# Will this change to a Trainium2 kernel pass its check?

The kernel runs 3 model parts in a row (glmedge, zamba, falcon3) on the 8 cores of one Trainium2 chip. It is written with Tile and Bass and kept as a source tree under src/, which a build step joins into one file. The check builds it, runs it in the instruction-level simulator with the race detector on, and compares the outputs with a reference. The source before the change passes.

## The change

~~~diff
--- a/src/common/residual.py
+++ b/src/common/residual.py
@@ -9,13 +9,15 @@
 def partial_sums(k):
     k.partials += 1
     return k.arena.tile(PARTIAL, [P, CORES, OWN + 2], BF16, "partial", k.partials)
-def add_parts(k, parts):
-    add, count = k.nc.vector.tensor_tensor, CORES
-    while count > 2:
-        count //= 2
-        add(parts[:, :count, :OWN], parts[:, :count, :OWN], parts[:, count : 2 * count, :OWN], ALU.add)
+def add_parts(k, parts, on_pe=True):
+    if on_pe:
+        bank = k.arena.single("parts")
+        for r in range(CORES):
+            k.nc.tensor.matmul(bank[:, :OWN], k.consts.ident[:], parts[:, r, :OWN], start=r == 0, stop=r == CORES - 1)
+        return bank[:, :OWN]
     total = k.arena.tile(TOTAL, [P, OWN], F32, "total")
-    add(total[:], parts[:, 0, :OWN], parts[:, 1, :OWN], ALU.add)
+    for r in range(1, CORES):
+        k.nc.gpsimd.tensor_tensor(total[:], total[:] if r > 1 else parts[:, 0, :OWN], parts[:, r, :OWN], ALU.add)
     return total[:]
 def send_turned(k, i, x, gain):
     nc = k.nc
--- a/src/falcon3/chain.py
+++ b/src/falcon3/chain.py
@@ -5,7 +5,7 @@
 from src.falcon3.qkv import operand, project
 from src.falcon3.rope import rotate, to_dimensions
 from src.falcon3.scores import attend
-def decode(k, f, x3, after):
+def decode(k, f, x3):
     rows, squares = pick_rows(k, f, x3)
     yield 1500
     send_rows(k, f, rows, squares)
@@ -27,8 +27,6 @@
     mixed = mix(k, f, probs_t, p_new, v_new)
     yield 1000
     k.stream.need("falcon3 out")
-    while not after():
-        yield 200
     project_out(k, f, mixed)
     yield k.exchange.left("falcon3") + 2500
     finish(k, f, x3)
--- a/src/glmedge/finish.py
+++ b/src/glmedge/finish.py
@@ -1,13 +1,14 @@
 from src.common.residual import X2, add_parts, send_turned
 from src.common.types import ALU, BF16, OWN, P, TILES
 def finish(k, g, i):
-    yield k.exchange.left(("a", i)) + (1000, 1000, 3000)[i]
-    total = add_parts(k, k.exchange.a[i][:])
+    yield k.exchange.left(("a", i)) + (2000, 1000, 8000)[i]
+    total = add_parts(k, k.exchange.a[i][:], on_pe=i != 1)
+    yield 4500 if i == 1 else 0
     if i == 0:
         g.all_x2 = k.arena.tile(X2, [P, TILES, OWN], BF16, "x2")
     x2 = g.x2[i] = g.all_x2[:, i, :]
     k.nc.vector.tensor_tensor(x2, total, g.x1[i][:], ALU.add)
-    yield 4000
+    yield (1500, 5500, 2500)[i]
     send_turned(k, i, x2, k.vectors.own("g_a_zamba"))
     if i == TILES - 1:
         yield k.exchange.left(("b", i)) + 3000
--- a/src/schedule.py
+++ b/src/schedule.py
@@ -50,7 +50,6 @@
     loom.weave(mlp.gate_up(k, g, 0, (0, 1)), second)
     z.load_weights()
     loom.until(lambda: last.done and second.done, second, last)
-    z.load_states()
     z.make_constants()
     f.make_constants()
     sides, keys_0 = [], Side(keys.turn_keys(k, f, 0), 8000)
@@ -76,13 +75,15 @@
             sides.append(factor)
         if i < 2:
             loom.weave(mlp.gate_up(k, g, i + 1, (1,)), keys_0, *sides)
+        if i == 0:
+            z.load_states()
     return sides
 def finished(k, g, z, i):
     end = glmedge_finish.finish(k, g, i)
     while i not in g.x2:
         yield next(end)
     after = next(end, 0)
-    yield k.exchange.left(("b", i)) + (1000, 4000, 4000)[i]
+    yield k.exchange.left(("b", i)) + (1000, 2500, 5000)[i]
     yield from inproj.factors(k, z, i)
     if after:
         yield 1000
@@ -96,10 +97,11 @@
         while 0 not in z.x3:
             yield next(end)
         ends.append(Side(end, 8000))
+        yield 1000
         while not turned.done:
             yield 500
         falcon3_rope.spread_zero(k, f)
-        yield from falcon3_chain.decode(k, f, z.x3[0], lambda: z.sent == 3)
+        yield from falcon3_chain.decode(k, f, z.x3[0])
     for i in range(3):
         rest = sides + ends
         if i:
--- a/src/zamba/finish.py
+++ b/src/zamba/finish.py
@@ -8,6 +8,7 @@
     yield k.exchange.left(("a", i)) + (0, 2000, 500)[i]
     factor = z.end_factor(i)
     rstd_of_parts(k, factor[:], sums(k.exchange.a[i][:]), ALL_CHANNELS, EPS)
+    yield 1500
     total = add_parts(k, k.exchange.a[i][:])
     if i == 0:
         z.all_x3 = k.arena.tile(X3, [P, TILES, OWN], BF16, "x3")
~~~

## Review

The diff makes add_parts write a PSUM bank named "parts" through arena.single, drops the wait on z.sent before project_out, and moves load_states. Who calls add_parts, where are single banks and the name "parts" defined, and who reads or sets sent and the states?

~~~text
$ grep -rnE 'add_parts|\.single\(|"parts"|def single|\.sent\b|load_states|TOTAL|project_out|partial_sums' src
src/schedule.py:53:    z.load_states()
src/schedule.py:102:        yield from falcon3_chain.decode(k, f, z.x3[0], lambda: z.sent == 3)
src/schedule.py:113:            loom.weave(out.project_out(k, z, i - 1), first, *rest)
src/schedule.py:124:    loom.weave(out.project_out(k, z, 2), *ends)
src/common/arena.py:59:    def single(self, name, dtype=F32):
src/common/vectors.py:37:        bank = k.arena.single("vectors_t", BF16)[:].rearrange("p (n f) -> p n f", n=8)
src/common/vectors.py:41:        bank = k.arena.single("spread")
src/common/residual.py:8:PARTIAL, TOTAL = Place("partial", 0, 4128, 2), Place("temp_a", 8192)
src/common/residual.py:9:def partial_sums(k):
src/common/residual.py:12:def add_parts(k, parts):
src/common/residual.py:17:    total = k.arena.tile(TOTAL, [P, OWN], F32, "total")
src/common/residual.py:25:    bank = k.arena.single("turned", BF16)[:].rearrange("p (n f) -> p n f", n=8)
src/zamba/mix.py:9:    bank = k.arena.single("val", BF16)
src/zamba/link.py:6:    bank = k.arena.single("cross")[:].rearrange("p (j f) -> p j f", j=4)
src/zamba/inproj.py:17:    bank = k.arena.single("factor_row")
src/zamba/decay.py:26:    sums = k.arena.single("sums")
src/zamba/plan.py:22:        self.sent = 0
src/zamba/plan.py:66:    def load_states(self):
src/zamba/conv.py:5:    bank = k.arena.single("conv")
src/zamba/finish.py:3:from src.common.residual import X3, add_parts
src/zamba/finish.py:11:    total = add_parts(k, k.exchange.a[i][:])
src/zamba/out.py:3:from src.common.residual import partial_sums
src/zamba/out.py:10:    bank = k.arena.single("mix_t", BF16)[:].rearrange("p (n f) -> p n f", n=8)
src/zamba/out.py:14:    partial = z.partial = partial_sums(k)
src/zamba/out.py:17:def project_out(k, z, i):
src/zamba/out.py:26:    z.sent = i + 1
src/glmedge/prologue.py:12:        bank = k.arena.single("x_t", BF16)[:].rearrange("p (n f) -> p n f", n=8)
src/glmedge/mlp.py:3:from src.common.residual import partial_sums
src/glmedge/mlp.py:44:        bank = k.arena.single("hid_t", BF16)[:].rearrange("p (n f) -> p n f", n=8)
src/glmedge/mlp.py:51:    partial = partial_sums(k)
src/glmedge/rope.py:24:    bank = k.arena.single("qk_t", BF16)[:].rearrange("p (n f) -> p n f", n=8)
src/glmedge/finish.py:1:from src.common.residual import X2, add_parts, send_turned
src/glmedge/finish.py:5:    total = add_parts(k, k.exchange.a[i][:])
src/glmedge/attention.py:25:    bank = k.arena.single("probs_t", BF16)[:].rearrange("p (n f) -> p n f", n=8)
src/glmedge/attention.py:30:    mix = k.arena.single("mix")
src/falcon3/mix.py:8:    bank = k.arena.single("fprobs_t", BF16)[:].rearrange("p (n f) -> p n f", n=8)
src/falcon3/mix.py:19:    spread = k.arena.single("p_new")
src/falcon3/mix.py:26:    out = k.arena.single("fmix")[:, : 2 * ROWS].rearrange("p (n r) -> p n r", n=2)
src/falcon3/handover.py:8:    bank = k.arena.single("rows_t", BF16)[:].rearrange("p (n f) -> p n f", n=8)
src/falcon3/handover.py:17:    total = k.arena.single("fsums")
(49 lines in all)
~~~

The grep shows add_parts used in the finish files of glmedge and zamba, sent set to 0 at src/zamba/plan.py:22, set again at src/zamba/out.py:26 and read at src/schedule.py:102, and load_states defined at src/zamba/plan.py:66. src/common/arena.py:59 defines single. How are its banks placed and named?

~~~text
$ cat -n src/common/arena.py | sed -n '1,80p'
1	from typing import NamedTuple
2	from src.common.types import F32, P
3	REGIONS = {
4	    "gate_up": 49152,
5	    "down": 24576,
6	    "qkv": 16384,
7	    "wo": 8192,
8	    "zin": 37120,
9	    "ring_a": 3 * 4128,
10	    "ring_b": 3 * 4128,
11	    "small_x": 1024,
12	    "const": 4288,
13	    "resid": 6784,
14	    "partial": 2 * 4128,
15	    "temp_a": 9216,
16	    "temp_b": 23072,
17	}
18	BANK = 2048
19	class Place(NamedTuple):
20	    region: str
21	    offset: int
22	    size: int = 0
23	    copies: int = 1
24	    def at(self, i):
25	        return START[self.region] + self.offset + (i % self.copies) * self.size
26	def starts():
27	    at, out = 0, {}
28	    for name, size in REGIONS.items():
29	        assert size % 32 == 0, name
30	        out[name] = at
31	        at += size
32	    return out
33	START = starts()
34	class Arena:
35	    MAIN, SIDE, SINGLE = (0, 2), (4,), (6, 7)
36	    def __init__(self, tc, stack):
37	        self.sbuf = stack.enter_context(tc.sbuf_pool(name="arena", bufs=1))
38	        self.psum = stack.enter_context(tc.psum_pool(name="banks", bufs=1))
39	        self.turn = {self.MAIN: 0, self.SIDE: 0, self.SINGLE: 0}
40	    def tile(self, place, shape, dtype, name, i=0):
41	        width = 4 if dtype == F32 else 2
42	        for n in shape[1:]:
43	            width *= n
44	        end = place.offset + (place.size * place.copies if place.size else width)
45	        assert end <= REGIONS[place.region] and (not place.size or width <= place.size), (name, end, width)
46	        return self.sbuf.tile(list(shape), dtype, name=f"{name}_{i}", offset=place.at(i))
47	    def _banks(self, name, slots, size, dtype):
48	        self.turn[slots] += 1
49	        at = slots[(self.turn[slots] - 1) % len(slots)] * BANK
50	        return self.psum.tile([P, size // (4 if dtype == F32 else 2)], dtype, name=name, offset=at)
51	    def pair(self, name):
52	        self.turn[self.MAIN] += 1
53	        at = self.MAIN[(self.turn[self.MAIN] - 1) % len(self.MAIN)]
54	        return [self.psum.tile([P, 512], F32, name=f"{name}_{n}", offset=(at + n) * BANK) for n in range(2)]
55	    def main(self, n, name):
56	        return self.psum.tile([P, 512], F32, name=name, offset=n * BANK)
57	    def wide(self, name):
58	        return self._banks(name, self.SIDE, 2 * BANK, F32)
59	    def single(self, name, dtype=F32):
60	        return self._banks(name, self.SINGLE, BANK, dtype)
~~~

arena.py rotates single over banks 6 and 7, so a third single reuses the first bank. Hazards: a bank or TOTAL gone stale across the new yields in glmedge finish; load_states moved later; falcon3 sends unordered with zamba. Who shares temp_a, ident and the partial or exchange memory?

~~~text
$ grep -rnE 'Place\(|def (weave|until|step|left|pick)|ident|exchange\.|class (Side|Loom|Exchange)|import.*(Side|Loom|Exchange)' src
src/schedule.py:2:from src.common.weave import Side, drain
src/schedule.py:16:    loom, due = k.loom, k.exchange.due
src/schedule.py:85:    yield k.exchange.left(("b", i)) + (1000, 4000, 4000)[i]
src/schedule.py:136:        k.exchange.close()
src/common/arena.py:19:class Place(NamedTuple):
src/common/stream.py:42:            at = Place(place.region, place.offset + first * columns * 2)
src/common/weave.py:2:class Side:
src/common/weave.py:17:class Loom:
src/common/weave.py:24:    def weave(self, main, *sides):
src/common/weave.py:29:    def until(self, ready, *sides):
src/common/root.py:23:        lane = self.k.exchange.lane()
src/common/root.py:24:        cc = self.k.exchange.cc
src/common/root.py:31:        staged = self.k.exchange.staged[n][:, :, tiles.start : tiles.stop]
src/common/root.py:32:        self.send(self.k.exchange.staged[n][:], lambda r: staged[:, r].rearrange("p i c -> p (i c)"), x.rearrange("p i c -> p (i c)"))
src/common/root.py:33:        self.waiting += [(self.rows(n, i), self.k.exchange.staged[n][:, :, i]) for i in tiles]
src/common/consts.py:4:AT = {name: Place("const", 256 * i) for i, name in enumerate(("ident", "upto", "after", "ones", "hide"))}
src/common/consts.py:5:EPSILONS = Place("const", 256 * len(AT))
src/common/consts.py:10:        self.ident = square("ident")
src/common/consts.py:15:        self._select(self.ident, 0.0, 1.0, ALU.not_equal, 1)
src/common/transposes.py:4:        nc.tensor.transpose(bank[:columns, n, :rows], block, consts.ident[:rows, :rows])
src/common/vectors.py:4:RAW, TURNED, ROW, SPREAD = Place("const", 1344), Place("const", 1600), Place("const", 1728), Place("const", 2304)
src/common/vectors.py:5:PAIRS_RAW, PAIRS = Place("const", 4160), Place("const", 4192)
src/common/exchange.py:4:RING_A, RING_B = Place("ring_a", 0, 4128, 3), Place("ring_b", 0, 4128, 3)
src/common/exchange.py:5:SMALL = Place("small_x", 0)
src/common/exchange.py:14:class Exchange:
src/common/exchange.py:28:    def left(self, key):
src/common/residual.py:6:X1, ROUNDED, X2, X3 = Place("resid", 0, 1024, TILES), Place("resid", 3072, 512, TILES), Place("resid", 3072), Place("resid", 0)
src/common/residual.py:7:SENT, JUNK = Place("resid", 4608, 544, TILES), Place("resid", 6240)
src/common/residual.py:8:PARTIAL, TOTAL = Place("partial", 0, 4128, 2), Place("temp_a", 8192)
src/common/residual.py:29:    k.exchange.gather(("b", i), k.exchange.b[i][:], sent[:])
src/common/kernel.py:3:from src.common.exchange import Exchange
src/common/kernel.py:9:from src.common.weave import Loom, Side
src/zamba/inproj.py:11:    rstd_of_parts(k, factor[:], sums(k.exchange.b[i][:]), WIDTH, EPS)
src/zamba/inproj.py:14:    nc.vector.tensor_scalar_mul(diagonal[:, 0, :], k.consts.ident[:], factor[:])
src/zamba/inproj.py:15:    nc.vector.scalar_tensor_tensor(diagonal[:, 1, :], k.consts.ident[:], factor[:], diagonal[:, 0, :], ALU.mult, ALU.subtract)
src/zamba/inproj.py:33:        k.stream.mark = nc.tensor.matmul(z.steps[i], k.exchange.operand(i, n), z.wdt[:, n, :], start=n == 0, stop=n == KT - 1).ins.name
src/zamba/inproj.py:36:        k.stream.mark = nc.tensor.matmul(bank[:, :P], z.wbc[:, n, :], k.exchange.operand(i, n), start=n == 0, stop=n == KT - 1).ins.name
src/zamba/inproj.py:45:            k.stream.mark = k.nc.tensor.matmul(to, w, k.exchange.operand(i, n), start=n == 0, stop=n == KT - 1).ins.name
src/zamba/inproj.py:56:        products = [(bank[:, :CHANNELS], k.exchange.operand(i, n), z.wz[n], n == 0, n == KT - 1) for n in range(first, first + EACH)]
src/zamba/inproj.py:57:        used, last = [k.exchange.b[i], *z.wz.tiles_of(first, first + EACH)], first + EACH == KT
(99 lines in all)
~~~

That grep did not print how weave treats yield 0, nor all temp_a sharers. It names src/common/exchange.py:14 as the class behind the k.exchange.a[i] that add_parts reads. Open hazards remain the send order, the banks, and the states. How are exchanges keyed, which ring slots do they take, and which semaphores count arrivals?

~~~text
$ cat -n src/common/exchange.py | sed -n '1,80p'
1	from src.common.arena import Place
2	from src.common.types import BF16, CORES, F32, OWN, P, TILES, U16
3	ROW = OWN + 2
4	RING_A, RING_B = Place("ring_a", 0, 4128, 3), Place("ring_b", 0, 4128, 3)
5	SMALL = Place("small_x", 0)
6	GROUP = [list(range(CORES))]
7	LANES = 44
8	OPEN = 2
9	LATENCY = 9000
10	def sums(view):
11	    return view[..., OWN:ROW].bitcast(F32)
12	def words(view):
13	    return view.bitcast(U16)
14	class Exchange:
15	    def __init__(self, tc, arena, stack, loom):
16	        nc = tc.nc
17	        self.nc, self.used, self.loom, self.due, self.open = nc, 0, loom, {}, []
18	        self.a = [arena.tile(RING_A, [P, CORES, ROW], BF16, "ring_a", i) for i in range(TILES)]
19	        self.b = [arena.tile(RING_B, [P, CORES, ROW], BF16, "ring_b", i) for i in range(TILES)]
20	        self.small = arena.tile(SMALL, [P, CORES, 64], BF16, "small_x")
21	        self.staged = [nc.dram_tensor(f"staged_{i}", [P, CORES, tiles, OWN], BF16) for i, tiles in enumerate((TILES, TILES - 1))]
22	        self.staged_last = nc.dram_tensor("staged_last", [16, CORES, 2 * OWN], BF16)
23	        into = [t[:] for t in (*self.a, *self.b, self.small, *self.staged, self.staged_last)]
24	        self.cc = stack.enter_context(tc.collective(replica_groups=GROUP, shared_outs=into, sems=LANES))
25	    def lane(self):
26	        self.used += 1
27	        return self.cc.sems[self.used - 1]
28	    def left(self, key):
29	        return max(0, self.due[key] - self.loom.clock)
30	    def _send(self, key, dst, src, **how):
31	        self.due[key] = self.loom.clock + LATENCY
32	        lane, own = self.lane(), self.lane()
33	        inc = self.cc.remote_dma_broadcast_einops(words(dst), words(src), remote_sem=lane, local_sem=own, **how)
34	        self.cc.wait_inc(lane, inc, acquire=[dst])
35	        self.open.append((own, src))
36	        self.close(OPEN)
37	    def close(self, count=0):
38	        while len(self.open) > count:
39	            own, src = self.open.pop(0)
40	            inc = self.nc.gpsimd.remote_dma_broadcast_local_sem_inc
41	            self.cc.wait_inc(own, inc, acquire_for_writing=[src], block_collective=True)
42	    def gather(self, key, dst, src):
43	        self._send(key, dst, src, repeat="R p f -> S p R f")
44	    def scatter(self, key, dst, src):
45	        self._send(key, dst, src, rearrange="R p S f -> S p R f")
46	    def operand(self, i, n):
47	        return self.b[i][:, n // 2, n % 2 * P : n % 2 * P + P]
~~~

exchange.py shows fixed rings a and b of three slots, two fresh lane semaphores per _send (lines 25-27 and 32), and wait_inc with acquire=[dst] at line 34. project_out of falcon3, whose wait on z.sent is removed, is followed in the diff's decode by a yield and finish. Which exchange slot or partial does it write?

~~~text
$ cat -n src/falcon3/out.py | sed -n '1,50p'
1	from src.common.types import BF16, CORES, OWN
2	from src.falcon3.config import BATCH, HEADS
3	from src.falcon3.plan import PART
4	GROUP, BLOCK = 32, 512
5	def project_out(k, f, mix_t):
6	    nc = k.nc
7	    bank = k.arena.single("fwo")
8	    for n in range(2 * HEADS):
9	        head, half = n // 2, n % 2
10	        for group in range(4):
11	            x = mix_t[:, half, head * BATCH : head * BATCH + BATCH]
12	            w = f.wo[n, group * BLOCK : group * BLOCK + BLOCK]
13	            out = bank[GROUP * group : GROUP * group + BATCH, :]
14	            nc.tensor.matmul(out, x, w, start=n == 0, stop=n == 2 * HEADS - 1, tile_position=(0, GROUP * group))
15	    part = f.tile(PART, [BATCH, CORES, OWN], BF16, "fpart")
16	    for group in range(4):
17	        copy = nc.vector.tensor_copy if group % 2 else nc.scalar.copy
18	        rows = bank[GROUP * group : GROUP * group + BATCH, :].rearrange("p (s c) -> p s c", s=2)
19	        copy(part[:, 2 * group : 2 * group + 2, :], rows)
20	    k.exchange.scatter("falcon3", k.exchange.a[0][:BATCH, :, :OWN], part[:])
~~~

Lines 15-20 answer: project_out fills PART from src/falcon3/plan.py and scatters it into every core's exchange.a[0], the slot zamba's finish(0) reads as parts. Bank "fwo" is a rotating single too. Where does PART lie, and which region does it share once z.sent no longer holds it back?

~~~text
$ cat -n src/falcon3/plan.py | sed -n '1,75p'
1	from src.common.arena import Place
2	from src.common.stream import Weight
3	from src.common.types import ALU, BF16, P, WIDTH
4	from src.falcon3.config import BATCH, FIRST, HEAD, HEADS, NAME, STEP
5	WQ, WK, WV, WO = Place("gate_up", 0), Place("gate_up", 16384), Place("gate_up", 24576), Place("gate_up", 32768)
6	VALUES, KEYS_T = Place("down", 0), (Place("wo", 0), Place("down", 16384))
7	SEL, SEL_X, BY_ROW = Place("const", 3968), Place("const", 4000), Place("const", 4224)
8	KEYS = Place("temp_b", 0, 2048, 4), Place("temp_a", 0, 2048, 4)
9	BY_COS, BY_SIN, TURNED, V_NEW, PART = (Place("temp_a", at) for at in (0, 1024, 2048, 2560, 0))
10	Q_SPREAD, SCORES, PROBS = Place("temp_a", 4096), Place("temp_a", 4096), Place("temp_a", 5152)
11	X_T, OUT = Place("temp_a", 6144), Place("temp_a", 6144)
12	Q_T, K_NEW, DIAGONAL, P_NEW, MIX_T, FACTOR, STATS, SQUARES, PROBS_T = (
13	    Place("temp_a", at) for at in (7168, 7296, 7360, 7424, 7488, 7616, 7680, 7712, 5696)
14	)
15	ROWS_T, SENT = Place("temp_a", 7840), Place("temp_a", 3072)
16	class Falcon3:
17	    def __init__(self, k):
18	        self.k, self.w, self.keys = k, k.of(NAME), {}
19	    def tile(self, place, shape, dtype, name):
20	        return self.k.arena.tile(place, shape, dtype, name)
21	    def load_vectors(self):
22	        w, v = self.w, self.k.vectors
23	        v.pair("g_a_falcon", w["g_a"])
24	        for name in ("cos", "sin"):
25	            v.spread(name, w[name][0, :])
26	    def make_constants(self):
27	        nc = self.k.nc
28	        self.cos, self.sin = self.k.vectors.on_all("cos"), self.k.vectors.on_all("sin")
29	        nc.vector.memset(self.cos[96:, :], 1.0)
30	        nc.vector.memset(self.sin[96:, :], 0.0)
31	        self.by_row = self.tile(BY_ROW, [P, HEADS, 4, 4], BF16, "by_row")
32	        self.sel, self.sel_x = self.tile(SEL, [P, 4, 4], BF16, "sel"), self.tile(SEL_X, [P, 2, BATCH], BF16, "sel_x")
33	        self._ones(self.by_row, [[-16, HEADS], [-36, 4], [-1, 4]], 0)
34	        self._ones(self.sel, [[-36, 4], [-1, 4]], 0)
35	        self._ones(self.sel, [[-36, 4], [-1, 4]], -16, clear=False)
36	        self._ones(self.sel_x, [[-STEP * BATCH, 2], [-STEP, BATCH]], -FIRST)
37	    def _ones(self, tile, pattern, base, clear=True):
38	        if clear:
39	            self.k.nc.vector.memset(tile[:], 0.0)
40	        self.k.nc.gpsimd.affine_select(
41	            out=tile[:], in_=tile[:], compare_op=ALU.not_equal, fill=1.0, base=base, pattern=pattern, channel_multiplier=1
42	        )
43	    def load_weights(self):
44	        k, w = self.k, self.w
45	        self.wq, self.wk, self.wv = (
46	            Weight(k, at, f"f{name}", WIDTH, n, 2, "pair") for at, name, n in ((WQ, "wq", HEADS * HEAD), (WK, "wk", HEAD), (WV, "wv", HEAD))
47	        )
48	        for weight, name in ((self.wq, "w_q"), (self.wk, "w_k"), (self.wv, "w_v")):
49	            weight.add("falcon3 qkv", w[name])
50	        self.values = []
51	        for first in range(0, BATCH, 4):
52	            tile = self.tile(Place(VALUES.region, VALUES.offset + first * 1024), [P, 4, 2 * HEAD], BF16, f"values{first}")
53	            source = self.cached("v_past", slice(first, first + 4))
54	            k.stream.add("falcon3 values", tile, *((tile[:, b, :], source[:, b, :]) for b in range(4)))
55	            self.values.append(tile)
56	        self.wo = Weight(k, WO, "fwo", HEADS * HEAD, WIDTH, 1)
57	        self.wo.add("falcon3 out", w["w_o"])
58	    def cached(self, name, batches):
59	        return self.w[name][batches].rearrange("b o (p n) e -> p b (o n e)", p=P)
~~~

plan.py line 9 puts PART at temp_a 0, which reaches past the falcon3 SENT at temp_a 3072 (line 15), if PART spans CORES times OWN BF16. exchange.py line 36 closes a send only after two later ones. Does src/falcon3/handover.py send rows from SENT, making that close the deciding order?

~~~text
$ cat -n src/falcon3/handover.py | sed -n '1,60p'
1	from src.common.transposes import turn
2	from src.common.types import ALU, BF16, CORES, F32, P
3	from src.falcon3.config import BATCH, FIRST, STEP
4	from src.falcon3.plan import ROWS_T, SENT, SQUARES
5	ROWS = 2 * BATCH
6	def pick_rows(k, f, x3):
7	    nc = k.nc
8	    bank = k.arena.single("rows_t", BF16)[:].rearrange("p (n f) -> p n f", n=8)
9	    turn(nc, k.consts, bank, [x3[:, j::2] for j in range(2)])
10	    picked = bank[:, :2, FIRST : FIRST + STEP * ROWS : STEP]
11	    rows, squares = f.tile(ROWS_T, [P, 2, ROWS], BF16, "rows_t_sb"), f.tile(SQUARES, [P, 2, ROWS], BF16, "fsquares")
12	    nc.vector.tensor_copy(rows[:], picked)
13	    nc.vector.tensor_tensor(squares[:], rows[:], rows[:], ALU.mult)
14	    return rows, squares
15	def send_rows(k, f, rows, squares):
16	    nc = k.nc
17	    total = k.arena.single("fsums")
18	    for n in range(2):
19	        nc.tensor.matmul(total[:, :ROWS], k.consts.ones[:], squares[:, n, :], start=n == 0, stop=n == 1)
20	    sent = f.tile(SENT, [P, CORES, 64], BF16, "fsent")
21	    gain = k.vectors.own("g_a_falcon").unsqueeze(1).unsqueeze(3).to_broadcast([P, 4, 2, BATCH])
22	    for half in range(2):
23	        mine = rows[:, :, half * BATCH : half * BATCH + BATCH].unsqueeze(1).to_broadcast([P, 4, 2, BATCH])
24	        nc.vector.tensor_tensor(sent[:, half::2, :ROWS].rearrange("p s (n b) -> p s n b", n=2), mine, gain, ALU.mult)
25	        sums = total[:, half * BATCH : half * BATCH + BATCH].unsqueeze(1).to_broadcast([P, 4, BATCH])
26	        nc.vector.tensor_copy(sent[:, half::2, ROWS:].bitcast(F32), sums)
27	    k.exchange.scatter("rows", k.exchange.small[:], sent[:])
~~~

Line 27 shows that SENT is scattered into small with the lane scheme, so its local close needs two later sends before PART overwrites temp_a 3072. The hazard is concrete; it depends on how many sends fall between. Several hunks lie in src/schedule.py: which sends come after x3[0], and what now orders decode with them?

~~~text
$ cat -n src/schedule.py | sed -n '40,119p'
40	        yield from wo.attention_out(k, g, 2, side=True)
41	        yield from wo.second_norm(k, g, 2)
42	    return Side(last_tile())
43	def mlp_part(k, g, z, f, last):
44	    loom = k.loom
45	    first, second = Side(mlp.factor(k, g, 0)), Side(mlp.factor(k, g, 1))
46	    loom.until(lambda: first.done, first)
47	    k.stream.need("gate and up")
48	    k.stream.release(4)
49	    loom.stream.wait = 0
50	    loom.weave(mlp.gate_up(k, g, 0, (0, 1)), second)
51	    z.load_weights()
52	    loom.until(lambda: last.done and second.done, second, last)
53	    z.load_states()
54	    z.make_constants()
55	    f.make_constants()
56	    sides, keys_0 = [], Side(keys.turn_keys(k, f, 0), 8000)
57	    for i in range(3):
58	        turned = Side(mlp.turn_hidden(k, g, i), 3000)
59	        if i < 2:
60	            loom.until(lambda: i + 1 in g.factor_m, *sides)
61	            loom.weave(mlp.gate_up(k, g, i + 1, (0,)), turned, keys_0, *sides)
62	        else:
63	            drain(keys_0)
64	            z.start()
65	            loom.until(lambda: 0 in z.row, *sides)
66	            k.stream.need("values")
67	            loom.weave(inproj.project_steps_and_states(k, z, 0), turned, *sides)
68	            loom.weave(inproj.project_values(k, z, 0, (0, 1)), turned, *sides)
69	        loom.until(lambda: turned.done, turned, *sides)
70	        k.stream.need("down")
71	        k.stream.rate = 190.0
72	        loom.weave(mlp.down(k, g, i), keys_0, *sides)
73	        sides.append(Side(finished(k, g, z, i)))
74	        if i == 0:
75	            factor = Side(mlp.factor(k, g, 2))
76	            sides.append(factor)
77	        if i < 2:
78	            loom.weave(mlp.gate_up(k, g, i + 1, (1,)), keys_0, *sides)
79	    return sides
80	def finished(k, g, z, i):
81	    end = glmedge_finish.finish(k, g, i)
82	    while i not in g.x2:
83	        yield next(end)
84	    after = next(end, 0)
85	    yield k.exchange.left(("b", i)) + (1000, 4000, 4000)[i]
86	    yield from inproj.factors(k, z, i)
87	    if after:
88	        yield 1000
89	        yield from end
90	def zamba_part(k, g, z, f, sides):
91	    loom = k.loom
92	    turned = Side(keys.turn_keys(k, f, 1))
93	    ends, before = [turned], None
94	    def first_output():
95	        end = zamba_finish.finish(k, z, 0, g.x2[0])
96	        while 0 not in z.x3:
97	            yield next(end)
98	        ends.append(Side(end, 8000))
99	        while not turned.done:
100	            yield 500
101	        falcon3_rope.spread_zero(k, f)
102	        yield from falcon3_chain.decode(k, f, z.x3[0], lambda: z.sent == 3)
103	    for i in range(3):
104	        rest = sides + ends
105	        if i:
106	            loom.until(lambda: i in z.row, *rest)
107	            loom.weave(inproj.project_steps_and_states(k, z, i), before, *rest)
108	        first = Side(chain.decays_and_links(k, z, i))
109	        if i:
110	            loom.weave(inproj.project_values(k, z, i, (0, 1)), before, first, *rest)
111	            loom.until(lambda: before.done, before, first, *rest)
112	            k.stream.need("out")
113	            loom.weave(out.project_out(k, z, i - 1), first, *rest)
114	            if i == 2:
115	                k.root.store()
116	            ends.append(Side(first_output() if i == 1 else zamba_finish.finish(k, z, i - 1, g.x2[i - 1])))
117	            rest = sides + ends
118	        loom.weave(inproj.project_values(k, z, i, (2, 3)), first, *rest)
119	        before = Side(chain.values_and_mix(k, z, i))
~~~

schedule.py starts first_output after project_out(0), at i == 1 (line 116), and zamba's later project_out calls are (1) and (2); the lambda on line 102 held PART back until the last. How long does decode in src/falcon3/chain.py, which the diff edits, run between send_rows and project_out?

~~~text
$ cat -n src/falcon3/chain.py | sed -n '1,60p'
1	from src.falcon3.finish import finish, store
2	from src.falcon3.handover import pick_rows, send_rows
3	from src.falcon3.mix import mix, spread_new, turn_probs
4	from src.falcon3.out import project_out
5	from src.falcon3.qkv import operand, project
6	from src.falcon3.rope import rotate, to_dimensions
7	from src.falcon3.scores import attend
8	def decode(k, f, x3, after):
9	    rows, squares = pick_rows(k, f, x3)
10	    yield 1500
11	    send_rows(k, f, rows, squares)
12	    yield k.exchange.left("rows")
13	    operand(k, f)
14	    yield 2000
15	    k.stream.need("falcon3 qkv")
16	    turned, v_new = rotate(k, f, project(k, f))
17	    yield 2500
18	    q_t, k_new = to_dimensions(k, f, turned)
19	    yield 1500
20	    probs = attend(k, f, q_t, k_new)
21	    yield 3500
22	    probs_t, diagonal = turn_probs(k, f, probs)
23	    yield 1200
24	    p_new = spread_new(k, f, diagonal)
25	    yield 700
26	    k.stream.need("falcon3 values")
27	    mixed = mix(k, f, probs_t, p_new, v_new)
28	    yield 1000
29	    k.stream.need("falcon3 out")
30	    while not after():
31	        yield 200
32	    project_out(k, f, mixed)
33	    yield k.exchange.left("falcon3") + 2500
34	    finish(k, f, x3)
35	    yield 9000
36	    store(k)
~~~

Between send_rows and project_out the fixed yields are 700 to 3500 each, plus left("rows"), and nothing counts sends there now; PART may precede the second later send. The library must decide the effect. From exchange.py line 41: what does acquire_for_writing do in lib, and does a pending send source hold its memory against a new tile?

~~~text
$ grep -rnE 'acquire_for_writing|block_collective|local_sem_inc|in flight|not (yet )?(waited|acquired)' lib/concourse
(library or docs, not printed)
~~~

The grep pointed to lib/concourse/kernels/custom_comms/mesh.py:109, on a ReduceScatter whose source the peers read, and quad_alltoall.py:753-757, in the chip-square exchange's own wait_inc. They did not show a new tile over a pending source. How do the docs treat tile release and an overlapping placed tile?

~~~text
$ grep -rnE 'acquire_for_writing|offset=|overlapping tile|same (bytes|memory|slot).*(tile|wait)|released? (tile|slot)|stale' docs
(library or docs, not printed)
~~~

The docs grep pointed to docs/trainium-docs/programming-models/02-tile.md:48-64 for placed tiles; it did not show a pending-source rule. Those lines decide PART over an unclosed SENT. What happens if the older tile is named again after the newer one is written?

~~~text
$ cat -n docs/trainium-docs/programming-models/02-tile.md | sed -n '44,70p'
(library or docs, not printed)
~~~

02-tile.md line 48 answers in part: a placed tile's first write is held until tiles written before it on its bytes are used for the last time. Line 62 gives a deadlock at the compile where one instruction writes a tile lying on the bytes of another tile that it reads. A circle through a later close of SENT is an inference from line 48. The number of sends between rows and PART was not proved, so that circle is likely, not certain. How does the check of the changed kernel end?

## Verdict

1. The change drops the z.sent == 3 wait before falcon3's project_out, sums parts in rotating PSUM banks, moves load_states and retimes the finishes.
2. src/falcon3/plan.py lines 9 and 15 put PART at temp_a 0 and SENT at temp_a 3072. handover.py lines 20-27 fill and scatter SENT; out.py lines 15-20 fill and scatter PART, so they share bytes if PART spans 4096.
3. exchange.py lines 35-41: within _send, a send's source is closed by a GpSimd wait_inc once two later sends have been opened; close() at src/schedule.py:136 closes what is still open. The old wait held PART until project_out(2) had sent (src/zamba/out.py line 26), so likely two sends lay between.
4. Now chain.py yields alone separate them. Likely rows go out after glmedge's last gather and PART follows project_out(1) but precedes project_out(2): one send between. The falcon3 scatter would then itself close SENT.
5. PART's first write waits for SENT's last use, that close; the close stands behind the scatter of PART, which needs PART. That is a circle, hence deadlock.
6. The arrival in exchange.a[0] likely needs no more: rows from each core follow its add_parts.
7. Open: banks 6 and 7 across yield 0, TOTAL across yield 4500 in glmedge finish, since weave was not read; load_states' memory and queue; the exact clock in step 4. Step 3 to 5 weighs most.

Forecast: deadlock.

## The check

~~~text
tile_stack_glmedge_zamba_falcon3.py: 48 modules, 1603 lines
E   concourse.bass_interp.DeadlockException: Deadlock detected!
E   Tile fpart_0_3767 (needed by I-3768, InstTensorCopy from src/falcon3/out.py:19) is waiting for a slot of tag 'offset=180544 bytes=4096 bufs=1 align_bytes=32' of pool 'arena' (bufs=1); live tiles on the bytes of that tag's free slots: fsent_0_2804.
E   If tiles on the same bytes must be live at the same time, give one of them other bytes, for example with offset= or a larger ring window.
Core 0 deadlocked waiting for tile slot fpart_0_3767 (space=SB, bytes=524288, tag=Some("offset=180544 bytes=4096 bufs=1 align_bytes=32_arena_95")) in I-3768
(cores stuck: [0]; every core's waits and its program are in check.log)
1 failed
~~~

## Finding the cause

The run answered with a scheduler deadlock at the build: fpart waits for fsent on the same bytes, at src/falcon3/out.py:19. add_parts now uses TOTAL at temp_a 8192 in one branch alone, so those 1024 bytes may suit SENT. Which other tiles are placed in temp_a?

~~~text
$ grep -rnE temp_a src
src/common/arena.py:15:    "temp_a": 9216,
src/common/residual.py:8:PARTIAL, TOTAL = Place("partial", 0, 4128, 2), Place("temp_a", 8192)
src/glmedge/plan.py:14:SILU, HID, HID_T = Place("temp_a", 0, 768, 2), Place("temp_a", 1536, 768, 4), Place("temp_a", 4608, 1536, 2)
src/falcon3/plan.py:8:KEYS = Place("temp_b", 0, 2048, 4), Place("temp_a", 0, 2048, 4)
src/falcon3/plan.py:9:BY_COS, BY_SIN, TURNED, V_NEW, PART = (Place("temp_a", at) for at in (0, 1024, 2048, 2560, 0))
src/falcon3/plan.py:10:Q_SPREAD, SCORES, PROBS = Place("temp_a", 4096), Place("temp_a", 4096), Place("temp_a", 5152)
src/falcon3/plan.py:11:X_T, OUT = Place("temp_a", 6144), Place("temp_a", 6144)
src/falcon3/plan.py:13:    Place("temp_a", at) for at in (7168, 7296, 7360, 7424, 7488, 7616, 7680, 7712, 5696)
src/falcon3/plan.py:15:ROWS_T, SENT = Place("temp_a", 7840), Place("temp_a", 3072)
~~~

The list shows TOTAL as the one placement at temp_a 8192, with KEYS ending there (four times 2048) and the region ending at 9216, so 1024 free bytes exist for SENT after glmedge's finish. What does check.log say about fsent, fpart and the close that holds them?

~~~text
$ grep -rnE 'fsent|fpart|exchange\.py|total_0' check.log
13:Core 0, ins I-3772, InstRemoteDMABroadcastHostgenTriggerAnt from src/common/exchange.py:33 deadlocked waiting for instruction I-3770, InstTensorCopy from src/falcon3/out.py:19 to complete in instruction I-3772
14:Core 0, ins I-3772, InstRemoteDMABroadcastHostgenTriggerAnt from src/common/exchange.py:33 deadlocked waiting for instruction I-3771, InstTensorCopy from src/falcon3/out.py:19 to complete in instruction I-3772
15:Core 0, ins I-3772, InstRemoteDMABroadcastHostgenTriggerAnt from src/common/exchange.py:33 deadlocked waiting for instruction I-3768, InstTensorCopy from src/falcon3/out.py:19 to complete in instruction I-3772
16:Core 0, ins I-3772, InstRemoteDMABroadcastHostgenTriggerAnt from src/common/exchange.py:33 deadlocked waiting for instruction I-3769, InstTensorCopy from src/falcon3/out.py:19 to complete in instruction I-3772
17:Core 0, ins I-3773, InstRemoteWaitInc from src/common/exchange.py:34 deadlocked waiting for instruction I-3772, InstRemoteDMABroadcastHostgenTriggerAnt from src/common/exchange.py:33 to complete in instruction I-3773
18:Core 0, ins I-3774, InstRemoteWaitInc from src/common/exchange.py:41 deadlocked waiting for instruction I-3773, InstRemoteWaitInc from src/common/exchange.py:34 to start in instruction I-3774
30:Core 0, ins I-3786, InstRemoteDMABroadcastHostgenTriggerAnt from src/common/exchange.py:33 deadlocked waiting for instruction I-3785, InstRemoteWaitInc from src/common/pipeline.py:8 to complete in instruction I-3786
31:Core 0, ins I-3786, InstRemoteDMABroadcastHostgenTriggerAnt from src/common/exchange.py:33 deadlocked waiting for instruction I-3774, InstRemoteWaitInc from src/common/exchange.py:41 to start in instruction I-3786
32:Core 0, ins I-3787, InstRemoteWaitInc from src/common/exchange.py:34 deadlocked waiting for instruction I-3786, InstRemoteDMABroadcastHostgenTriggerAnt from src/common/exchange.py:33 to complete in instruction I-3787
33:Core 0, ins I-3788, InstRemoteWaitInc from src/common/exchange.py:41 deadlocked waiting for instruction I-3787, InstRemoteWaitInc from src/common/exchange.py:34 to start in instruction I-3788
34:Core 0, ins I-3823, InstTensorReduce from src/common/norms.py:9 deadlocked waiting for instruction I-3787, InstRemoteWaitInc from src/common/exchange.py:34 to complete in instruction I-3823
41:Core 0, ins I-3828, InstMatmult from src/falcon3/finish.py:11 deadlocked waiting for instruction I-3773, InstRemoteWaitInc from src/common/exchange.py:34 to complete in instruction I-3828
43:Core 0, ins I-3829, InstMatmult from src/falcon3/finish.py:11 deadlocked waiting for instruction I-3773, InstRemoteWaitInc from src/common/exchange.py:34 to complete in instruction I-3829
45:Core 0, ins I-3830, InstMatmult from src/falcon3/finish.py:11 deadlocked waiting for instruction I-3773, InstRemoteWaitInc from src/common/exchange.py:34 to complete in instruction I-3830
[cut]
~~~

check.log answers: scatter I-3772 waits for the four fpart copies of out.py:19, and the close I-3774 (exchange.py:41) waits behind I-3772 and I-3773, while fpart itself waits for fsent. The temp_a list leaves TOTAL as the one placement at 8192. Does the kernel pass with SENT there, and the z.sent wait still absent?

The message names fpart_0_3767, which waits for a slot held by fsent_0_2804. PART (temp_a 0, 4096 bytes by the message) covers SENT (temp_a 3072). exchange.py:34-41 closes a send once two later ones are open, or at the close() of src/schedule.py:136. The copies of src/falcon3/out.py:19 wait for the last use of fsent, likely the close I-3774; I-3774 waits to start behind I-3773, which waits for the scatter I-3772, and I-3772 waits for those same copies. The change took the while-loop on z.sent == 3 out of src/falcon3/chain.py, so PART is now written before project_out(2) has sent. SENT, [P, 8, 64] in BF16 or 1024 bytes, fits temp_a 8192 to 9216, the bytes of TOTAL, used by glmedge's finish(1), whose x2 precedes row 1 and therefore decode.

~~~diff
--- a/src/falcon3/plan.py
+++ b/src/falcon3/plan.py
@@ -12,7 +12,7 @@
 Q_T, K_NEW, DIAGONAL, P_NEW, MIX_T, FACTOR, STATS, SQUARES, PROBS_T = (
     Place("temp_a", at) for at in (7168, 7296, 7360, 7424, 7488, 7616, 7680, 7712, 5696)
 )
-ROWS_T, SENT = Place("temp_a", 7840), Place("temp_a", 3072)
+ROWS_T, SENT = Place("temp_a", 7840), Place("temp_a", 8192)
 class Falcon3:
     def __init__(self, k):
         self.k, self.w, self.keys = k, k.of(NAME), {}
~~~

The scheduler's circle between fpart and fsent should be gone, since PART and SENT no longer share bytes, and the build likely completes. The kernel likely passes on 8 cores; the remaining doubt is the remote write into exchange.a[0], which the rows of all cores likely order.

~~~text
tile_stack_glmedge_zamba_falcon3.py: 48 modules, 1603 lines
Relative error of output 0 in the simulator: 4.297e-03
Relative error of output 1 in the simulator: 6.472e-03
Relative error of output 2 in the simulator: 7.220e-03
1 passed
~~~

## Why

In src/falcon3/plan.py, PART at temp_a 0 overlapped SENT at temp_a 3072. The change removed the src/falcon3/chain.py loop that held project_out until z.sent == 3. Each _send in src/common/exchange.py closes the oldest open source when more than two are open. The build stopped in Tile's scheduler: fpart waited for a slot held by fsent, scatter I-3772 waited for the fpart copies, and close I-3774 waited behind that scatter. The printed lines do not name the source that I-3774 closes; fsent is inferred. Moving SENT alone to temp_a 8192 let the changed kernel pass, which bears out the shared bytes as the cause; restoring the loop alone was not run.

In these runs, PART over SENT's bytes held with the z.sent loop, failed in the changed kernel without it, and the kernel passed without the loop once SENT lay elsewhere.

Read before the verdict: src/common/arena.py:1-80, src/common/exchange.py:1-80, src/falcon3/out.py:1-50, src/falcon3/plan.py:1-75, src/falcon3/handover.py:1-60, src/schedule.py:40-119, src/falcon3/chain.py:1-60, docs/trainium-docs/programming-models/02-tile.md:44-70.
